# Will this change to a Trainium2 kernel pass its check?

The kernel runs 3 model parts in a row (nomic, lumina, bloom560) on the 8 cores of one Trainium2 chip. It is written with Tile and Bass and kept as a source tree under src/, which a build step joins into one file. The check builds it, runs it in the instruction-level simulator with the race detector on, and compares the outputs with a reference. The source before the change passes.

## The change

~~~diff
--- a/src/common/attention.py
+++ b/src/common/attention.py
@@ -26,7 +26,7 @@
         self.neg = None if self.single else arena.tile(tag + "_neg", [P, 2, nk // chunk, 4], F32)
         self.low = arena.tile(tag + "_low", [P, 2, 4], BF)
         self.maxima, self.ready, self.twinned = {}, {}, {}
-        self.twins_free = None
+        self.twins_free = {}
         self.free = {}
         self.n_score = self.n_st = 0
         self.stored = {}
@@ -61,7 +61,7 @@
         half = self.chunk // 2
         q, k = (x[64:128, :] for x in b.twin)
         src = b.k[0:64, :].rearrange("p (c h n) -> p c h n", h=2, n=half)[:, :, 1]
-        self.pipe.wait("vector", self.twins_free)
+        self.pipe.wait("vector", self.twins_free.get(id(b.q)) or self.twins_free.get(None))
         self.nc.vector.tensor_copy(q, b.q[0:64, :])
         last = self.nc.vector.tensor_copy(k.rearrange("p (c n) -> p c n", n=half), src)
         self.twinned[id(b.twin)] = self.pipe.mark("vector", last)
@@ -96,7 +96,7 @@
     def step(self, i, b, t, tiles):
         nc, pipe, (slot, done) = self.nc, self.pipe, self.waiting.pop(0)
         mix, prob = self.mix[i % 2], self.prob[i % 2]
-        pipe.wait("scalar", done, self.free.get(("prob", i % 2)) if t == 0 else None)
+        pipe.wait("scalar", done, self.free.get(("prob", i % 2)) if t == 0 else None, self.free.pop(("prob", i % 2, t), None))
         made = pipe.mark("scalar", nc.scalar.activation(prob[t][:, : b.w], self.st[slot][:, : b.w], ACT.Exp, scale=self.scale))
         self.free["st", slot] = made
         def add():
@@ -138,6 +138,7 @@
             if blocks[i].twin and all(b.twin is not blocks[i].twin for b in blocks[1:i]):
                 plan.insert(max(0, len(plan) - len(units) - 2), (plan[max(0, len(plan) - len(units) - 2)][0], lambda b=blocks[i]: self.make_twin(b)))
         def take(g):
+            nonlocal plan
             while plan and plan[0][0] <= g:
                 plan.pop(0)[1]()
         self.rows(0, blocks[0])
@@ -148,7 +149,7 @@
         for step in steps[:2]:
             self.scores_t(*step)
         if late:
-            late()
+            plan = sorted(plan + late(), key=lambda entry: entry[0])
         take(-1)
         for g, (i, b, t) in enumerate(steps):
             add = self.step(i, b, t, tiles)
--- a/src/lumina/qkv.py
+++ b/src/lumina/qkv.py
@@ -112,14 +112,18 @@
         for unit, warm in zip(maxima[2:], (2, 5)):
             unit()
             att.keep_warm(warm)
+        att.twins_free[id(self.q[2])] = self.marks["v", TOKENS // P - 2]
         def late():
             self.apply(n - 1)
+            att.free["mix", 0] = att.free["inv", 0] = att.free["inv", 1] = self.marks["normed", n - 1]
             self.rotate(n - 1)
+            for t in (3, 5, 7):
+                att.free["prob", 0, t] = self.marks["turned", n - 1]
+            att.free["prob", 1] = self.marks["turned", n - 1]
+            return [(1, place)]
+        def place():
             self.place(n - 1, True)
-            for i in range(2):
-                att.free["prob", i], att.free["inv", i] = self.marks["turned", n - 1], self.marks["normed", n - 1]
-            att.free["mix", 0], att.free["mix", 1] = self.marks["normed", n - 1], self.marks["home1", n - 1]
-            att.twins_free = self.marks["home1", n - 1]
+            att.free["mix", 1] = att.twins_free[None] = self.marks["home1", n - 1]
         return late
     def tiles(self):
         return (
~~~

## Review

The diff splits the last-tile work late() of src/lumina/qkv.py into two parts and changes the marks stored in att.free and att.twins_free. Which tiles do apply, rotate and place of that file read and write, and which marks do they set?

~~~text
$ cat -n src/lumina/qkv.py | sed -n '1,80p'
1	from src.common import project
2	from src.common.kinds import ACT, ALU, BF, P
3	from src.lumina.config import BLOCK, COLS, HALF_CHUNKS, HEADS, TOKENS
4	from src.lumina.fold import V
5	TILES = ((2, "qk"), (1, "k"), (0, "q"))
6	class Heads:
7	    def __init__(self, nc, arena, consts):
8	        self.nc, self.consts = nc, consts
9	        self.v = arena.tile("l_v", [P, TOKENS // P, HEADS, 128], BF)
10	        for h in range(HEADS):
11	            nc.gpsimd.memset(self.v[:, :, h, 0:64] if h == 1 else self.v[:, :, h, 64:128], 1.0)
12	        self.q, self.k = ([arena.tile(f"l_{key}{h}", [P, TOKENS], BF) for h in range(HEADS)] for key in "qk")
13	        for tile in self.q + self.k:
14	            nc.gpsimd.memset(tile[64:128, :], 0.0)
15	        for tile in self.k:
16	            nc.gpsimd.memset(tile[64:65, :], 1.0)
17	        self.eps = arena.eps[1e-6]
18	        self.homes = {"k": self.k[0:2], "q": self.q[0:2], "qk": (self.q[2], self.k[2])}
19	        self.units = [(at, gain, b) for at, gain in TILES for b in range(2)]
20	        self.marks = {}
21	    def take(self, x, fold, tables):
22	        self.x, self.wf, self.bias, self.bv = x, fold.out, fold.bias, fold.bv
23	        self.tables, self.mats, self.turns = tables.base.tables, tables.mats, tables.tile
24	    def at(self, what, u):
25	        return self.marks.get((what, u))
26	    def project(self, u):
27	        at, _, b = self.units[u]
28	        self.pipe.wait("tensor", self.at("normed", u - 3))
29	        out = self.ps[u % 3].rearrange("p (r n) -> p r n", n=BLOCK)
30	        for c in range(HALF_CHUNKS):
31	            last = self.nc.tensor.matmul(out, self.wf[:, c, 128 * at : 128 * at + 128], self.x[:, 4 * b : 4 * b + 4, c, :],
32	                                         start=c == 0, stop=c == HALF_CHUNKS - 1)
33	        self.pipe.wait("scalar", self.pipe.mark("tensor", last), self.at("ms", u - 2))
34	        one = self.nc.scalar.activation(self.sq[u % 2], self.ps[u % 3], ACT.Square, bias=self.bias[:, at : at + 1])
35	        self.marks["sq", u] = self.pipe.mark("scalar", one)
36	    def values(self, t0):
37	        nc, pipe, v = self.nc, self.pipe, self.v
38	        pipe.wait("tensor", self.at("v", t0 - 2))
39	        for t in range(2):
40	            pairs = [(self.x[:, t0 + t, c, :], self.wf[:, c, V]) for c in range(HALF_CHUNKS)]
41	            last = project.accumulate(nc, self.pv[:, t, :], pairs + [(self.consts.ones_b[0:1, :], self.bv[0:1, :])])
42	        pipe.wait("scalar", pipe.mark("tensor", last))
43	        parts = self.pv.rearrange("p t (h e) -> p t h e", e=64)
44	        nc.scalar.copy(v[:, t0 : t0 + 2, 0:3:2, 0:64], parts[:, :, 0:3:2, :])
45	        self.marks["v", t0] = pipe.mark("scalar", nc.scalar.copy(v[:, t0 : t0 + 2, 1, 64:128], parts[:, :, 1, :]))
46	    def norm(self, u):
47	        nc, pipe, i = self.nc, self.pipe, u % 2
48	        pipe.wait("tensor", self.marks["sq", u], self.at("ln", u - 2))
49	        self.marks["ms", u] = pipe.mark("tensor", nc.tensor.matmul(self.ms[i], self.consts.head_mean, self.sq[i], start=True, stop=True))
50	        pipe.wait("scalar", self.marks["ms", u], self.at("normed", u - 2))
51	        self.marks["ln", u] = pipe.mark("scalar", nc.scalar.activation(self.rms[i], self.ms[i], ACT.Ln, bias=self.eps))
52	        pipe.wait("scalar", self.marks["ln", u])
53	        self.marks["rms", u] = pipe.mark("scalar", nc.scalar.activation(self.rms[i], self.rms[i], ACT.Exp, scale=-0.5))
54	    def apply(self, u):
55	        nc, pipe, i = self.nc, self.pipe, u % 2
56	        pipe.wait("vector", self.marks["rms", u])
57	        at = self.units[u][0]
58	        one = nc.vector.scalar_tensor_tensor(self.nrm[i], self.ps[u % 3], self.bias[:, at : at + 1], self.rms[i], ALU.add, ALU.mult)
59	        self.marks["normed", u] = pipe.mark("vector", one)
60	    def rotate(self, u):
61	        nc, pipe, i = self.nc, self.pipe, u % 2
62	        _, gain, b = self.units[u]
63	        span = slice(512 * b, 512 * b + 512)
64	        pipe.wait("vector", self.marks["normed", u], self.at("turned", u - 2))
65	        for to, table in zip((self.a[i], self.b[i]), self.tables):
66	            one = nc.vector.tensor_tensor(to, self.nrm[i], table[:, span], ALU.mult)
67	        free = [self.at("home0", u - 2), self.at("home1", u - 2)] if u < len(self.units) - 1 else self.marks["v", TOKENS // P - 2]
68	        pipe.wait("tensor", pipe.mark("vector", one), free)
69	        nc.tensor.matmul(self.turn[u], self.mats[gain][0], self.a[i], start=True, stop=False)
70	        one = nc.tensor.matmul(self.turn[u], self.mats[gain][1], self.b[i], start=False, stop=True)
71	        self.marks["turned", u] = pipe.mark("tensor", one)
72	    def place(self, u, alone=False):
73	        nc, pipe = self.nc, self.pipe
74	        _, gain, b = self.units[u]
75	        span = slice(512 * b, 512 * b + 512)
76	        both = ("scalar", nc.scalar.copy), ("scalar", nc.scalar.copy) if alone else ("vector", nc.vector.tensor_copy)
77	        for h, (engine, copy) in enumerate(both):
78	            pipe.wait(engine, self.marks["turned", u])
79	            one = copy(self.homes[gain][h][0:64, span], self.turn[u][64 * h : 64 * h + 64])
80	            self.marks[f"home{h}", u] = pipe.mark(engine, one)
~~~

Answer: for u = n-1, apply (line 58) has vector read ps[u % 3] and rms and write nrm; rotate (lines 66-71) has vector write a and b and tensor write turn[u]; place(u, True) has scalar copy turn[u] into self.q[0] and self.q[1], columns 512 to 1023 (lines 18-19, 79). Where do these PSUM and SBUF tiles lie, which att tiles share their bytes, and how is run ordered before late?

~~~text
$ cat -n src/lumina/qkv.py | sed -n '80,140p'
80	            self.marks[f"home{h}", u] = pipe.mark(engine, one)
81	    def run(self, att, maxima):
82	        n, self.pipe = len(self.units), att.pipe
83	        self.sq, self.nrm, self.a, self.b = (att.prob[0][2 * i : 2 * i + 2] for i in range(4))
84	        self.rms = [tile[:] for tile in att.inv]
85	        self.ms = [att.score[0][:, 512 * i : 512 * i + 512] for i in range(2)]
86	        self.turn = [att.st[u % 2][:] for u in range(n - 1)] + [att.mix[1][:]]
87	        self.ps = [att.score[1][:, 0:512], att.score[1][:, 512:1024], att.mix[0][:]]
88	        self.pv = att.mix[1][:, : 2 * COLS].rearrange("p (t n) -> p t n", t=2)
89	        att.n_score = 1
90	        for s in range(n):
91	            if s >= 3:
92	                self.place(s - 3)
93	            if s >= 1:
94	                self.norm(s - 1)
95	            self.project(s)
96	            if s >= 2:
97	                self.rotate(s - 2)
98	                self.values(2 * (s - 2))
99	            if s >= 1:
100	                self.apply(s - 1)
101	        self.rotate(n - 2)
102	        att.free["score", 1] = self.marks["normed", n - 2]
103	        maxima[0]()
104	        self.norm(n - 1)
105	        att.free["score", 0], att.free["mix", 1] = self.marks["ln", n - 1], self.marks["v", TOKENS // P - 2]
106	        att.keep_warm(3)
107	        maxima[1]()
108	        att.keep_warm(1)
109	        for u in (n - 3, n - 2):
110	            self.place(u, True)
111	            att.free["st", u % 2] = self.marks["home1", u]
112	        for unit, warm in zip(maxima[2:], (2, 5)):
113	            unit()
114	            att.keep_warm(warm)
115	        def late():
116	            self.apply(n - 1)
117	            self.rotate(n - 1)
118	            self.place(n - 1, True)
119	            for i in range(2):
120	                att.free["prob", i], att.free["inv", i] = self.marks["turned", n - 1], self.marks["normed", n - 1]
121	            att.free["mix", 0], att.free["mix", 1] = self.marks["normed", n - 1], self.marks["home1", n - 1]
122	            att.twins_free = self.marks["home1", n - 1]
123	        return late
124	    def tiles(self):
125	        return (
126	            [(t, ("tensor", "vector", "scalar")) for t in [*self.q, *self.k, self.x, self.wf]]
127	            + [(t, ("vector",)) for t in self.tables] + [(t, ("tensor",)) for t in (self.turns, self.bv, self.consts.ones_b)]
128	            + [(self.v, ("tensor", "scalar")), (self.bias, ("scalar", "vector")), (self.consts.eps, ("scalar",))]
129	        )
~~~

The lines of rotate and place in src/lumina/qkv.py showed tensor writing turn[u] and scalar reading it. This read of src/common/attention.py, the other file of the diff, asks how Attention allots mix, prob, inv and st, and where each entry of free is waited for and replaced.

~~~text
$ cat -n src/common/attention.py | sed -n '1,80p'
1	from typing import Any, Callable, NamedTuple
2	from src.common.kinds import ACT, ALU, AX, BF, EXP_SET, F32, P
3	class Block(NamedTuple):
4	    q: Any
5	    k: Any
6	    v: Callable
7	    q0: int
8	    w: int
9	    top: bool
10	    store: Callable
11	    home: Any = None
12	    twin: Any = None
13	def halves(top):
14	    low, high = slice(0, 64), slice(64, 128)
15	    return (low, high) if top else (high, low)
16	class Attention:
17	    def __init__(self, arena, pipe, consts, tag, nk, chunk, scale, prob1=None):
18	        self.nc, self.pipe, self.consts, self.nk, self.chunk, self.scale = arena.nc, pipe, consts, nk, chunk, scale
19	        self.score = [arena.bank(f"score{i}", [P, 1024]) for i in range(2)]
20	        self.st = [arena.bank(f"st{i}", [P, 512]) for i in range(2)]
21	        self.mix = [arena.bank(f"mix{i}", [P, 512]) for i in range(2)]
22	        self.probs = [arena.tile(f"{tag}_prob{i}", [P, nk // P, 512], BF) for i in range(1 if prob1 else 2)]
23	        self.prob = [[tile[:, t, :] for t in range(nk // P)] for tile in self.probs] + ([prob1] if prob1 else [])
24	        self.inv = [arena.tile(f"{tag}_inv{i}", [P, 512], F32) for i in range(2)]
25	        self.single = nk == chunk
26	        self.neg = None if self.single else arena.tile(tag + "_neg", [P, 2, nk // chunk, 4], F32)
27	        self.low = arena.tile(tag + "_low", [P, 2, 4], BF)
28	        self.maxima, self.ready, self.twinned = {}, {}, {}
29	        self.twins_free = None
30	        self.free = {}
31	        self.n_score = self.n_st = 0
32	        self.stored = {}
33	    def tiles(self):
34	        all3 = ("tensor", "vector", "scalar")
35	        out = [(t, all3) for t in self.score] + [(t, ("tensor", "vector", "scalar")) for t in self.probs]
36	        out += [(t, all3) for t in self.st]
37	        out += [(t, all3) for t in self.mix] + [(t, ("vector", "scalar")) for t in self.inv]
38	        out += [] if self.single else [(self.neg, ("vector",))]
39	        return out + [(self.low, ("tensor", "vector")), (self.consts.low, ("tensor",))]
40	    def score_units(self, i, b):
41	        def unit(t, c):
42	            slot = self.n_score % 2
43	            self.n_score += 1
44	            ps = self.score[slot]
45	            self.pipe.wait("tensor", self.free.get(("score", slot)))
46	            rows, half = slice(b.q0 + t * P, b.q0 + (t + 1) * P), self.chunk // 2
47	            both = ps[:].rearrange("p (h n) -> p h n", h=2)[:, :, :half]
48	            split = b.twin and i > 0
49	            if split:
50	                self.pipe.wait("tensor", self.twinned[id(b.twin)])
51	            for h in range(2):
52	                part, k0 = slice(64 * h, 64 * h + 64) if split else slice(0, P), c * self.chunk + h * half
53	                q, k = (b.twin[0], b.twin[1][part, c * half : (c + 1) * half]) if split and h else (b.q, b.k[part, k0 : k0 + half])
54	                last = self.nc.tensor.matmul(both[:, h], q[part, rows], k, start=True, stop=True)
55	            self.pipe.wait("vector", self.pipe.mark("tensor", last), self.free.get(("low", i % 2)) if self.single else None)
56	            out = self.low[:, i % 2, t : t + 1] if self.single else self.neg[:, i % 2, c, t : t + 1]
57	            best = self.nc.vector.reduce_max(out, both, AX.XY, negate=True)
58	            self.free["score", slot] = self.maxima[i] = self.pipe.mark("vector", best)
59	        return [lambda t=t, c=c: unit(t, c) for c in range(self.nk // self.chunk) for t in range(b.w // P)]
60	    def make_twin(self, b):
61	        half = self.chunk // 2
62	        q, k = (x[64:128, :] for x in b.twin)
63	        src = b.k[0:64, :].rearrange("p (c h n) -> p c h n", h=2, n=half)[:, :, 1]
64	        self.pipe.wait("vector", self.twins_free)
65	        self.nc.vector.tensor_copy(q, b.q[0:64, :])
66	        last = self.nc.vector.tensor_copy(k.rearrange("p (c n) -> p c n", n=half), src)
67	        self.twinned[id(b.twin)] = self.pipe.mark("vector", last)
68	    def rows(self, i, b):
69	        nc, pipe, n, slot = self.nc, self.pipe, b.w // P, self.n_score % 2
70	        self.n_score, self.turned_at, ps = self.n_score + 1, slot, self.score[slot]
71	        low, made = self.low[:, i % 2, :n], self.maxima[i]
72	        if not self.single:
73	            neg = self.neg[:, i % 2]
74	            pipe.wait("vector", made, self.free.get(("low", i % 2)))
75	            made = pipe.mark("vector", nc.vector.tensor_tensor(low, neg[:, 0, :n], neg[:, 1, :n], ALU.min))
76	        pipe.wait("tensor", made, self.free.get(("score", slot)))
77	        for t in range(n):
78	            last = nc.tensor.matmul(ps[64:65, t * P : (t + 1) * P], low[:, t : t + 1], self.consts.ident, start=True, stop=True)
79	        self.turned = self.free["low", i % 2] = pipe.mark("tensor", last)
80	    def copy_rows(self, i, b):
~~~

The hunks at lines 96 and 138 of src/common/attention.py alter step and the planning in the attention run. This read asks how plan is built, at which g each unit is taken, and which engine instructions stand around take(-1) and take(1).

~~~text
$ cat -n src/common/attention.py | sed -n '81,160p'
81	        nc, pipe = self.nc, self.pipe
82	        engine, copy = ("vector", nc.vector.tensor_copy) if self.single and i else ("scalar", nc.scalar.copy)
83	        pipe.wait(engine, self.turned)
84	        made = pipe.mark(engine, copy(b.q[64:65, b.q0 : b.q0 + b.w], self.score[self.turned_at][64:65, : b.w]))
85	        self.ready[i] = self.free["score", self.turned_at] = made
86	    def next_st(self):
87	        slot = self.n_st % 2
88	        self.n_st += 1
89	        self.pipe.wait("tensor", self.free.get(("st", slot)))
90	        return slot, self.st[slot]
91	    def scores_t(self, i, b, t):
92	        slot, ps = self.next_st()
93	        self.pipe.wait("tensor", self.ready[i])
94	        one = self.nc.tensor.matmul(ps[:, : b.w], b.k[:, t * P : (t + 1) * P], b.q[:, b.q0 : b.q0 + b.w], start=True, stop=True)
95	        self.waiting.append((slot, self.pipe.mark("tensor", one)))
96	    def step(self, i, b, t, tiles):
97	        nc, pipe, (slot, done) = self.nc, self.pipe, self.waiting.pop(0)
98	        mix, prob = self.mix[i % 2], self.prob[i % 2]
99	        pipe.wait("scalar", done, self.free.get(("prob", i % 2)) if t == 0 else None)
100	        made = pipe.mark("scalar", nc.scalar.activation(prob[t][:, : b.w], self.st[slot][:, : b.w], ACT.Exp, scale=self.scale))
101	        self.free["st", slot] = made
102	        def add():
103	            pipe.wait("tensor", made, self.free.get(("mix", i % 2)) if t == 0 else None)
104	            last = nc.tensor.matmul(mix[:, : b.w], b.v(t), prob[t][:, : b.w], start=t == 0, stop=t == tiles - 1)
105	            if t == tiles - 1:
106	                self.free["prob", i % 2] = pipe.mark("tensor", last)
107	        return add
108	    def end(self, i, b, part):
109	        nc, pipe, (good, sums) = self.nc, self.pipe, halves(b.top)
110	        mix, inv = self.mix[i % 2], self.inv[i % 2]
111	        if part == 0:
112	            pipe.wait("scalar", self.free["prob", i % 2], self.free.get(("inv", i % 2)))
113	            self.inverted = pipe.mark("scalar", nc.scalar.activation(inv[good, : b.w], mix[sums, : b.w], ACT.Ln))
114	        elif part == 1:
115	            pipe.wait("scalar", self.inverted)
116	            self.inverted = pipe.mark("scalar", nc.scalar.activation(inv[good, : b.w], inv[good, : b.w], ACT.Exp, scale=-1.0))
117	        else:
118	            pipe.wait("vector", self.inverted)
119	            last = pipe.mark("vector", b.store(nc.vector, mix[good, : b.w], inv[good, : b.w]))
120	            self.free["mix", i % 2] = self.free["inv", i % 2] = last
121	            self.stored[id(b.home)] = (b.home, last)
122	    def begin(self, warm=0):
123	        self.nc.scalar.preload_act_table_set(EXP_SET)
124	        self.keep_warm(warm)
125	    def keep_warm(self, n):
126	        self.pipe.wait("tensor", self.free.get(("mix", 1)))
127	        for _ in range(n):
128	            self.nc.tensor.matmul(self.mix[1][:], self.consts.ident, self.consts.low[:].rearrange("p m n -> p (m n)"), start=True, stop=True)
129	    def run(self, blocks, late=None):
130	        tiles, self.waiting = self.nk // P, []
131	        early, lead = (5, 2) if self.single else (4, 3)
132	        turn_at = lambda i: tiles - early if i else tiles - 3
133	        plan = []
134	        for i in range(1, len(blocks)):
135	            units, last = self.score_units(i, blocks[i]), turn_at(i - 1) - lead
136	            first = tiles if i > 1 else last + 3
137	            plan += [(tiles * (i - 1) + last - (len(units) - 1 - n) * first // len(units), unit) for n, unit in enumerate(units)]
138	            if blocks[i].twin and all(b.twin is not blocks[i].twin for b in blocks[1:i]):
139	                plan.insert(max(0, len(plan) - len(units) - 2), (plan[max(0, len(plan) - len(units) - 2)][0], lambda b=blocks[i]: self.make_twin(b)))
140	        def take(g):
141	            while plan and plan[0][0] <= g:
142	                plan.pop(0)[1]()
143	        self.rows(0, blocks[0])
144	        take(-2)
145	        self.keep_warm(2 if late else 0)
146	        self.copy_rows(0, blocks[0])
147	        steps = [(i, b, t) for i, b in enumerate(blocks) for t in range(tiles)]
148	        for step in steps[:2]:
149	            self.scores_t(*step)
150	        if late:
151	            late()
152	        take(-1)
153	        for g, (i, b, t) in enumerate(steps):
154	            add = self.step(i, b, t, tiles)
155	            if t == turn_at(i) + 1 and i + 1 < len(blocks):
156	                self.copy_rows(i + 1, blocks[i + 1])
157	            if i and t in (0, 2, 3):
158	                self.end(i - 1, blocks[i - 1], (0, 2, 3).index(t))
159	            if t in (1, 3):
160	                take(g)
~~~

The reads showed that sq, nrm, a and b lie in prob[0][0..7], that turn[n-1] and pv lie in mix[1], and that take(g) runs at t in (1, 3), so the deferred place comes at g=1. Hazards: (A) q[0]/q[1] read before place; (B) twin memory reused early; (C) prob[0] rewritten early; (D) prob1 bytes; (E) mix[1]; (F) inv; (G) engine order. Where are the Attention object, the blocks, late and twins made?

~~~text
$ grep -rnE 'Attention\(|Block\(|twin|prob1|late\b|Heads\(|keep_warm|class Pipe|blocks' src
src/bloom560/inputs.py:65:            project.accumulate(self.nc, ps[:, i : i + 1], ((self.wqkv[:, i, c, :], self.shifts[:, 0, c : c + 1]) for c in range(CHUNKS)))
src/bloom560/inputs.py:73:            project.accumulate(self.nc, ps[:, j : j + 1], ((self.up[:, c, cols], self.shifts[:, 1, c : c + 1]) for c in range(CHUNKS)))
src/bloom560/mlp.py:10:        project.accumulate(nc, ps[:, d, :], ((ahead.wo[r][:, cols], mix[:, r, :]) for r in range(CHUNKS)))
src/bloom560/mlp.py:30:        project.accumulate(nc, ps[:, j, :], ((ahead.up[:, c, cols], gained[:, c, :]) for c in range(CHUNKS)))
src/bloom560/mlp.py:38:        project.accumulate(nc, ps[:, d, :], ((ahead.down[:, j, cols], hid[:, j, :]) for j in range(HID_TILES)))
src/bloom560/mlp.py:41:    project.keep_warm(nc, arena, consts, "bm", 12)
src/bloom560/attend.py:15:        project.accumulate(nc, ps[:, i, :], ((ahead.wqkv[:, i, c, :], gained[:, c, :]) for c in range(CHUNKS)))
src/bloom560/attend.py:29:        project.accumulate(nc, pv[:], ((h[:, c, :], ahead.wqkv[:, 2, c, :]) for c in range(CHUNKS)))
src/schedule.py:59:        heads = n_qkv.Heads(nc, arena, consts)
src/schedule.py:90:        blocks = pages.load()
src/schedule.py:91:        rest = Rest(nc, arena, consts, blocks)
src/schedule.py:95:            heads = l_qkv.Heads(nc, arena, consts)
src/schedule.py:99:        glu.run(nc, arena, "n", "n_glu", x1t[:].unsqueeze(1), blocks, len(blocks), [(acc, slice(0, n_config.MAIN), n_config.LAG)], hooks=hooks)
src/banks.py:5:    "xt": Banks(0, 1, 4), "xt_late": Banks(0, 1, 2), "tab": Banks(6, 1, 2), "qk": Banks(2, 1, 2), "turn": Banks(4, 1, 2), "vec": Banks(6, 1, 1), "mod": Banks(7, 1, 1),
src/common/pipe.py:2:class Pipe:
src/common/stream.py:35:        self.loads, self.blocks, self.result = loads, [], None
src/common/stream.py:44:                self.blocks.append(got)
src/common/stream.py:48:        while len(self.blocks) <= i:
src/common/stream.py:50:        return self.blocks[i]
src/common/project.py:1:def accumulate(nc, ps, pairs):
src/common/project.py:11:def keep_warm(nc, arena, consts, bank, n, mats=4):
src/common/attention.py:3:class Block(NamedTuple):
src/common/attention.py:12:    twin: Any = None
src/common/attention.py:17:    def __init__(self, arena, pipe, consts, tag, nk, chunk, scale, prob1=None):
src/common/attention.py:22:        self.probs = [arena.tile(f"{tag}_prob{i}", [P, nk // P, 512], BF) for i in range(1 if prob1 else 2)]
src/common/attention.py:23:        self.prob = [[tile[:, t, :] for t in range(nk // P)] for tile in self.probs] + ([prob1] if prob1 else [])
src/common/attention.py:28:        self.maxima, self.ready, self.twinned = {}, {}, {}
src/common/attention.py:29:        self.twins_free = None
src/common/attention.py:48:            split = b.twin and i > 0
src/common/attention.py:50:                self.pipe.wait("tensor", self.twinned[id(b.twin)])
src/common/attention.py:53:                q, k = (b.twin[0], b.twin[1][part, c * half : (c + 1) * half]) if split and h else (b.q, b.k[part, k0 : k0 + half])
src/common/attention.py:60:    def make_twin(self, b):
src/common/attention.py:62:        q, k = (x[64:128, :] for x in b.twin)
src/common/attention.py:64:        self.pipe.wait("vector", self.twins_free)
src/common/attention.py:67:        self.twinned[id(b.twin)] = self.pipe.mark("vector", last)
src/common/attention.py:124:        self.keep_warm(warm)
src/common/attention.py:125:    def keep_warm(self, n):
src/common/attention.py:129:    def run(self, blocks, late=None):
src/common/attention.py:134:        for i in range(1, len(blocks)):
src/common/attention.py:135:            units, last = self.score_units(i, blocks[i]), turn_at(i - 1) - lead
(95 lines in all)
~~~

The grep placed the pipe in src/common/pipe.py and the schedule in src/schedule.py, but its 40 lines stopped before src/lumina, so the makers of blocks and twins stay unshown. Beside src/lumina/qkv.py of the diff, src/bloom560 has an attend.py, so a like file is read: which blocks, in which order, with which q, twin and prob1 tiles?

~~~text
$ cat -n src/lumina/attend.py | sed -n '1,60p'
1	from src.common import exchange
2	from src.common.attention import Attention, Block, halves
3	from src.common.kinds import ALU, BF, P
4	from src.lumina.config import BLOCK, HEADS, QUERY_BLOCKS, SCALE, TOKENS
5	WARM = 14
6	def _store(send, top, q0, w):
7	    good, _ = halves(top)
8	    out = send[good, q0 // BLOCK : (q0 + w) // BLOCK, :]
9	    cut = lambda x: x.rearrange("p (s n) -> p s n", n=BLOCK)
10	    return lambda vector, mix, inv: vector.tensor_tensor(out, cut(mix), cut(inv), ALU.mult)
11	def attend(nc, tc, arena, pipe, consts, heads):
12	    q, k, v = heads.q, heads.k, heads.v
13	    send = [arena.tile(f"l_send{h}", [P if h == 1 else 64, 8, BLOCK], BF) for h in range(HEADS)]
14	    flat = heads.x[:].rearrange("p r c n -> p (r c n)")
15	    att = Attention(arena, pipe, consts, "l", TOKENS, TOKENS, SCALE, [flat[:, 512 * t : 512 * t + 512] for t in range(TOKENS // P)])
16	    kt = arena.tile("l_kt", [P, HEADS, TOKENS // 2], BF)
17	    wf = heads.wf[:].rearrange("p c n -> p (c n)")
18	    twins = [(wf[:, h * TOKENS : (h + 1) * TOKENS], kt[:, h, :]) for h in range(HEADS)]
19	    blocks = [
20	        Block(q[h], k[h], lambda t, h=h: v[:, t, h, :], q0, w, h != 1, _store(send[h], h != 1, q0, w), send[h], twins[h])
21	        for h in (2, 0, 1) for q0, w in QUERY_BLOCKS[h]
22	    ]
23	    pipe.begin()
24	    with tc.tile_critical(name="l_att", done=pipe.done):
25	        att.begin(WARM)
26	        maxima = att.score_units(0, blocks[0])
27	        with nc.named_scope("l_qkv"):
28	            late = heads.run(att, maxima)
29	        att.run(blocks, late)
30	        pipe.close(att.tiles() + heads.tiles() + [(kt, ("tensor", "vector"))], att.stored.values())
31	    recv = [arena.tile(f"l_recv{i}", [P if i == 0 else 64, 8, BLOCK], BF) for i in range(2)]
32	    groups = [[(recv[1][:], send[2][:])], [(recv[0][0:64], send[0][:]), (recv[0][64:128], send[1][64:128])]]
33	    exchange.all_to_all(tc, groups, "R p S n -> S p R n")
34	    return recv
~~~

The grep showed class Pipe at src/common/pipe.py line 2. Both altered waits, in make_twin and step, pass marks to pipe.wait: does wait accept None and a list, can a mark be falsy, and is each count monotone per engine?

~~~text
$ cat -n src/common/pipe.py | sed -n '1,60p'
1	ENGINES = ("tensor", "vector", "scalar")
2	class Pipe:
3	    def __init__(self, tc, name):
4	        self.nc = tc.nc
5	        self.sems = {e: tc.alloc_semaphore(f"{name}_{e}") for e in ENGINES}
6	        self.begin()
7	    def begin(self):
8	        self.count = dict.fromkeys(ENGINES, 0)
9	        self.seen = {e: dict.fromkeys(ENGINES, 0) for e in ENGINES}
10	        self.done = {}
11	    def mark(self, engine, inst):
12	        inst.then_inc(self.sems[engine], 1)
13	        self.count[engine] += 1
14	        return engine, self.count[engine]
15	    def wait(self, engine, *marks):
16	        for mark in (m for x in marks for m in (x if isinstance(x, list) else [x])):
17	            if mark is not None and self.seen[engine][mark[0]] < mark[1]:
18	                getattr(self.nc, engine).wait_ge(self.sems[mark[0]], mark[1])
19	                self.seen[engine][mark[0]] = mark[1]
20	    def close(self, tiles, early=()):
21	        for engine in ENGINES:
22	            mine = [tile[:] for tile, engines in tiles if engine in engines]
23	            if self.count[engine]:
24	                self.done[(self.sems[engine], self.count[engine])] = mine
25	        for tile, (engine, count) in early:
26	            self.done.setdefault((self.sems[engine], count), []).append(tile[:])
~~~

The lines of attend.py order the heads 2, 0, 1, with prob[1] laid over heads.x and the twins in wf and the tile l_kt. pipe.wait takes None, one mark or a list, and skips what is already seen; a mark is a non-empty tuple, so never falsy. What are QUERY_BLOCKS, TOKENS and the arena places of l_kt, l_prob0, l_inv and the tables?

~~~text
$ grep -rnE 'QUERY_BLOCKS =|^TOKENS|^HEADS|^COLS|^BLOCK|"l_|"score[01]|"st[01]|"mix[01]|"(mix|st|score)"|QUERY_BLOCKS' src
src/bloom560/config.py:1:TOKENS, DIM, CHUNKS = 16, 1024, 8
src/bloom560/config.py:2:HEADS, PAST, PARTS = 2, 512, 4
src/schedule.py:73:    with scope("l_ahead"):
src/schedule.py:105:    with scope("l_in"):
src/schedule.py:114:    with scope("l_qkv"):
src/schedule.py:126:    with scope("l_att"):
src/schedule.py:132:    with scope("l_mix"):
src/schedule.py:139:    with scope("l_ffn"):
src/schedule.py:154:        homes = lambda: [arena.tile(f"l_gather{i}", [P, 8, n], BF) for i, n in enumerate(l_config.OUT_PARTS)]
src/schedule.py:162:    with scope("l_out"):
src/schedule.py:163:        l_out = [Gather(tc, f"l_out{i}", None, home) for i, home in enumerate(homes)]
src/schedule.py:172:    with scope("l_out"):
src/banks.py:6:    "score0": Banks(0, 2, 1), "score1": Banks(2, 2, 1), "st0": Banks(4, 1, 1), "st1": Banks(5, 1, 1),
src/banks.py:7:    "mix0": Banks(6, 1, 1), "mix1": Banks(7, 1, 1),
src/banks.py:10:    "l_turned0": Banks(5, 1, 1), "l_turned1": Banks(1, 1, 1), "n_glu": Banks(4, 1, 2),
src/common/attention.py:45:            self.pipe.wait("tensor", self.free.get(("score", slot)))
src/common/attention.py:58:            self.free["score", slot] = self.maxima[i] = self.pipe.mark("vector", best)
src/common/attention.py:76:        pipe.wait("tensor", made, self.free.get(("score", slot)))
src/common/attention.py:85:        self.ready[i] = self.free["score", self.turned_at] = made
src/common/attention.py:89:        self.pipe.wait("tensor", self.free.get(("st", slot)))
src/common/attention.py:101:        self.free["st", slot] = made
src/common/attention.py:103:            pipe.wait("tensor", made, self.free.get(("mix", i % 2)) if t == 0 else None)
src/common/attention.py:120:            self.free["mix", i % 2] = self.free["inv", i % 2] = last
src/common/attention.py:126:        self.pipe.wait("tensor", self.free.get(("mix", 1)))
src/nomic/config.py:1:TOKENS, DIM, HIDDEN = 1280, 768, 3072
src/nomic/config.py:5:BLOCK = MAIN + REST
src/nomic/config.py:7:QUERY_BLOCKS = ((256, 512), (768, 512), (0, 256))
src/nomic/attend.py:4:from src.nomic.config import BLOCK, KEY_CHUNK, MAIN, QUERY_BLOCKS, REST, SCALE, SHARED_BLOCKS, TOKENS
src/nomic/attend.py:27:    own = [Block(q[0], k[0], lambda t: v[:, t, 0, :], q0, w, True, _own_store(send[0], q0, w), send[0]) for q0, w in QUERY_BLOCKS]
src/nomic/qkv.py:52:            pipe.wait("tensor", att.free.get(("mix", slot)))
src/nomic/qkv.py:60:            att.free["mix", slot] = pipe.mark("scalar", nc.scalar.copy(self.v[:, t0 : t0 + n, 1, 64:128], ps[:, :n, 64:128]))
src/lumina/mix.py:9:        pair = arena.tile("l_pair", [P, 4, BLOCK], BF)
src/lumina/mix.py:22:    x2 = arena.tile("l_x2", [P, DIM], F32)
src/lumina/mix.py:23:    stats = norm.RowStats(nc, arena, "l_ln", P, DIM)
src/lumina/mix.py:32:    project.keep_warm(nc, arena, consts, "l_turned0", 8)
src/lumina/mix.py:34:    hat = arena.tile("l_hat2", [P, DIM], BF)
src/lumina/mix.py:35:    both = arena.tile("l_h2both", [P, 2, CHUNKS, BLOCK], BF)
src/lumina/mix.py:43:            transpose.tokens_to_features(nc, arena, consts, ("l_turned0", "l_turned1"), hat[:, part], h2[:, cols], scale[:, cols],
src/lumina/config.py:1:TOKENS, HALF_DIM, DIM, HIDDEN = 1024, 768, 1536, 4096
src/lumina/config.py:3:HEADS, COLS = 3, 192
(120 lines in all)
~~~

The result gave banks.py lines 6-7: st0, st1, mix0, mix1 and the scores have separate banks 4, 5, 6, 7 and 0-3. It did not show the lumina QUERY_BLOCKS nor the SBUF places. src/nomic builds Blocks too. Does any other file set att.twins_free or pass late, and what are QUERY_BLOCKS and the arena places of kt, prob and inv?

~~~text
$ grep -rnE 'twins_free|QUERY_BLOCKS( =|, .*=)|_kt|l_prob|l_inv|l_low|att\.run|[^_]late\b|QUERY_BLOCKS.*= ' src
src/bloom560/inputs.py:65:            project.accumulate(self.nc, ps[:, i : i + 1], ((self.wqkv[:, i, c, :], self.shifts[:, 0, c : c + 1]) for c in range(CHUNKS)))
src/bloom560/inputs.py:73:            project.accumulate(self.nc, ps[:, j : j + 1], ((self.up[:, c, cols], self.shifts[:, 1, c : c + 1]) for c in range(CHUNKS)))
src/bloom560/mlp.py:10:        project.accumulate(nc, ps[:, d, :], ((ahead.wo[r][:, cols], mix[:, r, :]) for r in range(CHUNKS)))
src/bloom560/mlp.py:30:        project.accumulate(nc, ps[:, j, :], ((ahead.up[:, c, cols], gained[:, c, :]) for c in range(CHUNKS)))
src/bloom560/mlp.py:38:        project.accumulate(nc, ps[:, d, :], ((ahead.down[:, j, cols], hid[:, j, :]) for j in range(HID_TILES)))
src/bloom560/plan.py:15:    Buf("b_kt", TOKENS * PAST * 2, "l.mix", "b.att"),
src/bloom560/cache.py:17:        self.kt = self.arena.tile("b_kt", [P, TOKENS, PAST], BF)
src/bloom560/attend.py:15:        project.accumulate(nc, ps[:, i, :], ((ahead.wqkv[:, i, c, :], gained[:, c, :]) for c in range(CHUNKS)))
src/bloom560/attend.py:29:        project.accumulate(nc, pv[:], ((h[:, c, :], ahead.wqkv[:, 2, c, :]) for c in range(CHUNKS)))
src/common/project.py:1:def accumulate(nc, ps, pairs):
src/common/attention.py:29:        self.twins_free = None
src/common/attention.py:64:        self.pipe.wait("vector", self.twins_free)
src/common/attention.py:129:    def run(self, blocks, late=None):
src/common/attention.py:145:        self.keep_warm(2 if late else 0)
src/common/attention.py:150:        if late:
src/common/attention.py:151:            late()
src/nomic/config.py:7:QUERY_BLOCKS = ((256, 512), (768, 512), (0, 256))
src/nomic/attend.py:39:        att.run(blocks)
src/nomic/qkv.py:26:        project.accumulate(nc, ps[:], ((self.sel[which][:, c, :], self.xt[:, c, n0 : n0 + w]) for c in range(CHUNKS)))
src/nomic/qkv.py:55:                last = project.accumulate(nc, ps[:, t, :], ((self.xt[:, c, tok], self.sel[2][:, c, :]) for c in range(CHUNKS)))
src/lumina/config.py:6:QUERY_BLOCKS = (((0, 512), (512, 512)), ((0, 512), (512, 256), (768, 256)), ((0, 512), (512, 512)))
src/lumina/plan.py:32:    Buf("l_kt", HEADS * TOKENS, "l.qkv", "l.att"),
src/lumina/fold.py:38:            project.accumulate(nc, to, ((w(c)[:, at : at + n], self.shift[:, c : c + 1]) for c in range(CHUNKS)))
src/lumina/fold.py:42:        project.accumulate(nc, ps[:], ((self.shift_wide[:, c, :], w(c)[:, 2 * COLS :]) for c in range(CHUNKS)))
src/lumina/ahead.py:8:        return {0: self._begin, **self.tables.hooks(4), 11: self._modulate, 17: self._columns, **self.fold.hooks(18)}
src/lumina/ahead.py:12:    def _modulate(self):
src/lumina/attend.py:16:    kt = arena.tile("l_kt", [P, HEADS, TOKENS // 2], BF)
src/lumina/attend.py:28:            late = heads.run(att, maxima)
src/lumina/attend.py:29:        att.run(blocks, late)
src/lumina/qkv.py:41:            last = project.accumulate(nc, self.pv[:, t, :], pairs + [(self.consts.ones_b[0:1, :], self.bv[0:1, :])])
src/lumina/qkv.py:115:        def late():
src/lumina/qkv.py:122:            att.twins_free = self.marks["home1", n - 1]
src/lumina/qkv.py:123:        return late
~~~

The greps printed src/lumina/config.py lines 1 and 3 (TOKENS 1024, HEADS 3) and line 6 (QUERY_BLOCKS), while attend.py line 4 imports QUERY_BLOCKS from it and line 21 makes the blocks of it. How many blocks does each head have and with which q0 and w, so that the step g of every reader of q[0] can be counted?

~~~text
$ cat -n src/lumina/config.py | sed -n '1,30p'
1	TOKENS, HALF_DIM, DIM, HIDDEN = 1024, 768, 1536, 4096
2	CHUNKS, HALF_CHUNKS, TILES = DIM // 128, HALF_DIM // 128, TOKENS // 128
3	HEADS, COLS = 3, 192
4	BLOCK = 128
5	SCALE, EPS = 0.125, 1e-6
6	QUERY_BLOCKS = (((0, 512), (512, 512)), ((0, 512), (512, 256), (768, 256)), ((0, 512), (512, 512)))
7	HID_CORE = HIDDEN // 2
8	OUT_PARTS = (1024, 512)
9	LAG = 7
10	MOD_COLS = 9
11	SHIFT_A, SCALE_A, GATE_A, SHIFT_M, SCALE_M, GATE_M = (12 * i for i in range(6))
~~~

QUERY_BLOCKS gives blocks h=2 (i=0, 1), h=0 (i=2, 3), h=1 (i=4, 5, 6), 8 steps each. No other file sets twins_free. src/lumina/plan.py line 32 makes l_kt live from l.qkv to l.att. make_twin of q[2] may now write l_kt before turned of n-1: do tables, turns or any buffer still read by rotate(n-1) lie over l_kt?

~~~text
$ cat -n src/lumina/plan.py | sed -n '1,60p'
1	from src.common import attention, glu
2	from src.common.arena import Buf
3	from src.common.norm import row_bufs
4	from src.lumina.config import BLOCK, CHUNKS, COLS, DIM, HALF_CHUNKS, HEADS, LAG, MOD_COLS, OUT_PARTS, TILES, TOKENS
5	BUFS = [
6	    Buf("l_vec_rows", 256, "n.att", "n.att"),
7	    Buf("l_vec", 24 * 4, "n.att", "l.qkv"),
8	    *[Buf(f"l_{k}_nat", TILES * 32 * 2, "n.mix", "n.ffn2") for k in ("cos", "sin")],
9	    *[Buf(f"l_{k}_wide", TILES * 256, "n.ffn", "n.ffn2") for k in ("cos", "sin")],
10	    *[Buf(f"l_{k}", TOKENS * 2, "n.ffn2", "l.att") for k in ("cos", "sin")],
11	    Buf("l_cond", CHUNKS * 2, "n.mix", "n.ffn"),
12	    Buf("l_wmod", 2 * 3 * MOD_COLS * 256, "n.in", "n.ffn"),
13	    Buf("l_mymod", MOD_COLS * 4, "n.ffn", "n.ffn"),
14	    Buf("l_modrow", 512, "n.ffn", "n.ffn"),
15	    Buf("l_modrows", 512, "n.ffn", "n.rest"),
16	    Buf("l_mod", 72 * 4, "n.ffn", "l.ffn"),
17	    Buf("l_gate_a", DIM * 2, "l.qkv", "l.mix"),
18	    Buf("l_gate_m", DIM * 2, "l.mix", "l.out"),
19	    Buf("l_scale1", 2 * CHUNKS * 4, "n.in", "l.ffn"),
20	    Buf("l_mod0b", CHUNKS * 2, "n.ffn2", "n.rest"),
21	    Buf("l_mod0w", CHUNKS * 256, "n.ffn2", "n.rest"),
22	    *[Buf(f"l_w{h}", HALF_CHUNKS * 3 * COLS * 2, "n.mix", "n.rest") for h in range(2)],
23	    Buf("l_wf", HALF_CHUNKS * 3 * COLS * 2, "n.ffn2", "l.att"),
24	    Buf("l_fold", 2 * 3 * COLS * 4, "n.ffn2", "n.ffn2"),
25	    Buf("l_bqk", 3 * 4, "n.ffn", "l.att"),
26	    Buf("l_bv", COLS * 2, "n.ffn", "l.att"),
27	    Buf("l_hat", HALF_CHUNKS * BLOCK * 2, "l.in", "l.in"),
28	    Buf("l_xn", HALF_CHUNKS * BLOCK * 2, "l.in", "l.qkv"),
29	    Buf("l_xall", 8 * HALF_CHUNKS * BLOCK * 2, "n.ffn2", "l.att"),
30	    Buf("l_turns", 3 * 2 * 256, "n.ffn", "l.att"),
31	    *[Buf(f"l_{k}{h}", TOKENS * 2, "n.ffn", "l.att") for k in "qk" for h in range(HEADS)],
32	    Buf("l_kt", HEADS * TOKENS, "l.qkv", "l.att"),
33	    Buf("l_v", TILES * HEADS * 256, "n.ffn", "l.att"),
34	    *attention.bufs(Buf, "l", TOKENS, TOKENS, "l.qkv", "l.att", 1),
35	    *[Buf(f"l_send{i}", 8 * BLOCK * 2, "l.qkv", "l.mix") for i in range(3)],
36	    *[Buf(f"l_recv{i}", 8 * BLOCK * 2, "l.qkv", "l.mix") for i in range(2)],
37	    Buf("l_pair", 4 * BLOCK * 2, "l.mix", "l.mix"),
38	    Buf("l_x2", DIM * 4, "l.mix", "l.out"),
39	    Buf("l_hat2", DIM * 2, "l.mix", "l.mix"),
40	    Buf("l_h2both", 2 * CHUNKS * BLOCK * 2, "l.qkv", "l.ffn"),
41	    *[Buf(f"l_gather{i}", 8 * n * 2, "l.out", "b.ffn") for i, n in enumerate(OUT_PARTS)],
42	    Buf("l_part", DIM * 2, "l.ffn", "l.out"),
43	    Buf("l_parts", DIM * 2, "l.qkv", "l.out"),
44	    Buf("l_first", 8 * 16 * 2, "l.out", "b.in"),
45	    *glu.bufs(Buf, "l", 2 * BLOCK, LAG, "l.ffn", "l.ffn"),
46	    *row_bufs(Buf, "l_ln", "l.in", "l.mix"),
47	]
~~~

Line 160 of src/common/attention.py ended the earlier read inside the step loop. Turn[n-1] in mix[1] now stays unread until place at g=1: does the rest of the loop, from line 153 on, issue a keep_warm, a take or another write to mix[1] before take(1)?

~~~text
$ cat -n src/common/attention.py | sed -n '150,190p'
150	        if late:
151	            late()
152	        take(-1)
153	        for g, (i, b, t) in enumerate(steps):
154	            add = self.step(i, b, t, tiles)
155	            if t == turn_at(i) + 1 and i + 1 < len(blocks):
156	                self.copy_rows(i + 1, blocks[i + 1])
157	            if i and t in (0, 2, 3):
158	                self.end(i - 1, blocks[i - 1], (0, 2, 3).index(t))
159	            if t in (1, 3):
160	                take(g)
161	            if g + 2 < len(steps):
162	                self.scores_t(*steps[g + 2])
163	            add()
164	            take(g)
165	            if t == turn_at(i) and i + 1 < len(blocks):
166	                self.rows(i + 1, blocks[i + 1])
167	        for part in range(3):
168	            self.end(i, b, part)
169	def bufs(make, tag, nk, chunk, first, last, probs=2):
170	    out = [make(f"{tag}_prob{i}", nk // P * 1024, first, last) for i in range(probs)]
171	    out += [make(f"{tag}_inv{i}", 2048, first, last) for i in range(2)]
172	    out += [] if nk == chunk else [make(tag + "_neg", 8 * (nk // chunk) * 4, first, last)]
173	    return out + [make(tag + "_low", 16, first, last)]
~~~

The plan lines gave l_kt (32) the phases l.qkv to l.att; l_turns, l_cos and l_sin also live through l.att, so sharing is unlikely, the offsets being unread. Lines 153-166 showed no keep_warm before place at g=1, and no other mix[1] write until block 1 at g=8. Does the check agree that the kernel passes?

## Verdict

1. The change defers the place of unit 5 to g=1, wakes the q[2] twin after v,6, and guards prob[0][3], [5], [7] singly. 2. Readers of q[0]: block 2 is the first of head 0. The plan keys are -1 (twin), -1, 0, 2 (twin of q[0]), then 2 and 3; place has key 1, so it precedes that twin, which then waits home1 (line 64 of src/common/attention.py). Score units of block 2 wait for twinned. 3. Twin of q[2]: it overwrites wf. project(5) and values(6) precede v,6 on tensor, and scalar waits for their mark (qkv.py 42). The vector half of place(0) and place(1) is covered because rotate(3) makes tensor wait home1 of unit 1 before values(6). l_kt shares its phases with l_turns and the tables. 4. prob[0][0], [2], [4], [6] were last used by unit 4; scalar waited turned of unit 4 in place. prob[0][1] was read by the ms matmul of unit 5, which Ln awaited (50). The rest wait for turned of unit 5. prob[1] and inv keep equal marks. 5. mix[1]: keep_warm precedes rotate; block 1 writes at g=8 and waits home1. mix[0] waits normed. 6. Queues: each wait names a mark issued earlier in program order, so no cycle arises. Every wait in the pipe uses rising counts. 7. The heaviest risk, the early twin of q[2], comes out ordered. The arena offsets stay unread, a small open point.

Forecast: passes.

## The check

~~~text
tile_stack_nomic_lumina_bloom560.py: 45 modules, 2044 lines
Relative error of output 0 in the simulator: 3.917e-03
Relative error of output 1 in the simulator: 4.541e-03
Relative error of output 2 in the simulator: 6.202e-03
1 passed
~~~

## What the pass rests on

The check agreed: the kernel passed. A closer reading finds the v,6 wait of the q[2] twin redundant, since vector already waited rms of unit 5, a later scalar mark (lines 45, 53, 56). The key 1 of place, below key 2 of the q[0] twin, orders write and read. What happens with key 3?

The plan key 1 returned by late puts place(n - 1), which fills columns 512 to 1023 of rows 0 to 63 of q[0] and q[1], ahead of make_twin of q[0], whose key is 2. With key 3 the twin comes first, at g=2: twins_free holds no entry under None, so vector gets no wait, and its copy of q[0][0:64, :] meets columns that no place has written (the memset of line 14 covers rows 64 to 127). The read of those unwritten bytes should be reported.

~~~diff
--- a/src/lumina/qkv.py
+++ b/src/lumina/qkv.py
@@ -120,7 +120,7 @@
             for t in (3, 5, 7):
                 att.free["prob", 0, t] = self.marks["turned", n - 1]
             att.free["prob", 1] = self.marks["turned", n - 1]
-            return [(1, place)]
+            return [(3, place)]
         def place():
             self.place(n - 1, True)
             att.free["mix", 1] = att.twins_free[None] = self.marks["home1", n - 1]
~~~

bad read: the simulator likely stops at the vector tensor_copy at line 65 of src/common/attention.py, reading columns 512 to 1023 of l_q0 that are uninitialized or last written through another tensor.

~~~text
tile_stack_nomic_lumina_bloom560.py: 45 modules, 2044 lines
E   concourse.bass_interp.WorkerRaceCondition: Worker process crashed during simulation: 1 (exit code 1), 2 (exit code 1), 3 (exit code 1), 4 (exit code 1), 5 (exit code 1), 6 (exit code 1), 7 (exit code 1), 8 (exit code 1)
E   Worker 1 raised bass_rust.RaceCondition: Single-core race (core 0)
E   READ(l_q0_1354) without proper synchronization with prior op WRITE(l_q0_1354) which is Activation instruction #191, but this READ is only synchronized with Activation instructions through #187.
E   Prior Instruction I-3213 : ACT TensorCopy out=[dt.bfloat16@l_q0_1354_set+512:[[1024, 64], [1, 512]]] in=[dt.float32@mix1_2879_set:[[512, 64], [1, 512]]]  update:S[att_scalar]++1 layer=timed_kernel/l_att
E   Current Instruction I-3194 : DVE TensorCopy out=[dt.bfloat16@l_wf_1782_set+221184:[[3456, 64], [1, 1024]]] in=[dt.bfloat16@l_q0_1354_set:[[1024, 64], [1, 1024]]]  layer=timed_kernel/l_att
E   Prior WRITE AP: PhysicalAccessPattern(ap=[[1024, 64], [1, 512]], offset=512, dtype=dt.bfloat16, dynamic_ap_info=None, memref='l_q0_1354', memsetref='l_q0_1354_set', shape_register=None, bass_ap=None)
E   Current READ AP: PhysicalAccessPattern(ap=[[1024, 64], [1, 1024]], offset=0, dtype=dt.bfloat16, dynamic_ap_info=None, memref='l_q0_1354', memsetref='l_q0_1354_set', shape_register=None, bass_ap=None)
E   Shadow view of prior WRITE:1719
E   Shadow view of current READ:1724
E   Prior Instruction Traceback:
E     File "test_sim_stack_nomic_lumina_bloom560.py", line 1161, in test_tile_stack_nomic_lumina_bloom560
E       _rtest()
E     File "test_sim_stack_nomic_lumina_bloom560.py", line 867, in test_tile_stack_nomic_lumina_bloom560
E       _ret = tile_stack_nomic_lumina_bloom560_kernel(tc, ins, outs)
E     File "src/main.py:17, in tile_stack_nomic_lumina_bloom560_kernel
E       schedule__run(tc, ins, outs)
E     File "src/schedule.py:48, in schedule__run
E       schedule___layers(nc, tc, arena, stream, consts, common_pipe__Pipe(tc, "att"), ins, outs)
E     File "src/schedule.py:127, in schedule___layers
E       recv = lumina_attend__attend(nc, tc, arena, pipe, consts, heads)
E     File "src/lumina/attend.py:29, in lumina_attend__attend
E       att.run(blocks, late)
E     File "src/common/attention.py:161, in run
E       take(g)
E     File "src/common/attention.py:143, in take
E       plan.pop(0)[1]()
E     File "src/lumina/qkv.py:125, in place
E       self.place(n - 1, True)
E     File "src/lumina/qkv.py:79, in place
E       one = copy(self.homes[gain][h][0:64, span], self.turn[u][64 * h : 64 * h + 64])
E   Current Instruction Traceback:
E     File "test_sim_stack_nomic_lumina_bloom560.py", line 1161, in test_tile_stack_nomic_lumina_bloom560
E       _rtest()
E     File "test_sim_stack_nomic_lumina_bloom560.py", line 867, in test_tile_stack_nomic_lumina_bloom560
E       _ret = tile_stack_nomic_lumina_bloom560_kernel(tc, ins, outs)
E     File "src/main.py:17, in tile_stack_nomic_lumina_bloom560_kernel
E       schedule__run(tc, ins, outs)
E     File "src/schedule.py:48, in schedule__run
E       schedule___layers(nc, tc, arena, stream, consts, common_pipe__Pipe(tc, "att"), ins, outs)
E     File "src/schedule.py:127, in schedule___layers
...
E     File "src/common/attention.py:65, in make_twin
E       self.nc.vector.tensor_copy(q, b.q[0:64, :])
E   caused by RuntimeError: in instruction I-3194: OpDebugInfo(OpDebugInfoData { op_name: None, tensorizer_id: None, filename: Some("tile_stack_nomic_lumina_bloom560.py"), lineno: Some(1070), bass_funcname: Some("common_attention__Attention.make_twin"), kernel_name: Some("test_tile_stack_nomic_lumina_bloom560:timed_kernel/l_att"), 
E   (The other workers' errors are in this exception's `raised`, and on stderr.)
1 failed
~~~

## Why

In src/common/attention.py, make_twin copies rows 0 to 63 of l_q0 on vector; in src/lumina/qkv.py, place(n - 1) writes columns 512 to 1023 of those rows on scalar. In the passing version place has key 1 and this twin key 2, so home1 is already under twins_free[None] and vector waits for it on att_scalar. With key 3 the run raised RaceCondition on l_q0. It moved both issue order and stored mark, so it does not isolate the wait.

The try slipped in taking issue order for execution order: the detector named place's scalar write as the prior op, so it reported an unsynchronized read, not unwritten columns.

In these runs, the l_q0 copy issued before home1 was stored raced, and the copy issued after place, with vector having waited for home1, held.

Read before the verdict: src/lumina/qkv.py:1-80, src/lumina/qkv.py:80-140, src/common/attention.py:1-80, src/common/attention.py:81-160, src/lumina/attend.py:1-60, src/common/pipe.py:1-60, src/lumina/config.py:1-30, src/lumina/plan.py:1-60, src/common/attention.py:150-190.
